# Will this change to a Trainium2 kernel pass its check?

The kernel runs 3 model parts in a row (mamba780, stable3, mt5d) on the 8 cores of one Trainium2 chip. It is written with Tile and Bass and kept as a source tree under src/, which a build step joins into one file. The check builds it, runs it in the instruction-level simulator with the race detector on, and compares the outputs with a reference. The source before the change passes.

## The change

~~~diff
--- a/src/mt5d/ffn.py
+++ b/src/mt5d/ffn.py
@@ -17,9 +17,9 @@
     nc.vector.tensor_tensor(out=g1[:], in0=ps[:, 2:, :], in1=roots, op=ALU.mult)
     d["hid"] = kit.sbuf("d.hid", [128, 2, T], BF16)
     nc.vector.scalar_tensor_tensor(out=d["hid"][:], in0=g3[:], scalar=0.5, in1=g1[:], op0=ALU.mult, op1=ALU.mult)
-def send_hidden(kit, d):
+def send_hidden(kit, d, *more):
     d["every"] = kit.sbuf("d.all", [128, 8, 2 * T], BF16)
-    gather(kit, (d["every"][:], d["hid"][:].rearrange("p i t -> p (i t)"), "R p c -> S p R c"))
+    gather(kit, (d["every"][:], d["hid"][:].rearrange("p i t -> p (i t)"), "R p c -> S p R c"), *more)
 def down(kit, d):
     every = d["every"]
     ps = kit.bank(1, "d_down", [T, OUT])
--- a/src/mt5d/memory.py
+++ b/src/mt5d/memory.py
@@ -21,7 +21,7 @@
 def values(kit, d, r):
     if r == 0:
         d["vm"] = kit.sbuf("d.vm", [128, RT, MINE], BF16)
-    ps = kit.bank((3, 6, 7)[r % 3], f"vm_ps{r}", [128, MINE])
+    ps = kit.bank(2 + r % 3, f"vm_ps{r}", [128, MINE])
     over_k(kit, ps[:], [d["memT"][:, k, 128 * r : 128 * r + 128] for k in range(KD)], [d["w_cv"][:, k, :] for k in range(KD)])
     (kit.nc.vector.tensor_copy if r % 2 else kit.nc.scalar.copy)(d["vm"][:, r, :], ps[:])
 
--- a/src/mt5d/plan.py
+++ b/src/mt5d/plan.py
@@ -31,8 +31,8 @@
     **{f"d.g{i}": (WIN + 17472 + 768 * i, 768) for i in range(4)},
     "d.junk": (WIN + 20544, 768),
     "d.R": (WIN + 21312, 384),
-    "d.all": (ACTS, 3072),
-    "d.all2": (ACTS + 3072, 3072),
+    "d.all": (V1, 3072),
+    "d.all2": (V1 + 3072, 3072),
     "d.small": (_A, 512),
     "d.gain_rows": (ACTS + 19936, 1536),
 }
--- a/src/schedule.py
+++ b/src/schedule.py
@@ -63,13 +63,11 @@
     qkv.fresh(kit, s)
     attention(kit, s, d)
     memory.transposed(kit, d)
-    memory.keys(kit, d, 0)
-    warm_bank(kit, 4, 4)
+    warm_bank(kit, 4, 6)
     stable_out.output(kit, s, 0)
     gather(kit, stable_out.send_y(kit, s, 0))
-    memory.keys(kit, d, 1)
-    for r in range(5):
-        memory.values(kit, d, r)
+    for half in range(2):
+        memory.keys(kit, d, half)
 def attention(kit, s, d):
     for name in ("S", "G", "P", "pn", "dg"):
         s[name] = {}
@@ -119,8 +117,9 @@
     selfattn.softmax(kit, d)
     selfattn.mixed(kit, d)
     stream.send_heads(kit, d, "d.all")
-    stable_out.output(kit, s, 1)
-    warm_bank(kit, 2, 10)
+    for r in range(5):
+        memory.values(kit, d, r)
+    warm_bank(kit, 2, 8)
     kit.stream.hold(stream.add_heads(kit, d, d["w_o"]))
     mt5d_loads.outward(kit, d, "co")
     out.store(kit, y0[:, :1536])
@@ -132,8 +131,9 @@
     cross.queries(kit, d)
     warm_bank(kit, 3, 2)
     cross.attend(kit, d)
-    stream.send_heads(kit, d, "d.all2", stable_out.send_y(kit, s, 1))
-    warm_bank(kit, 2, 20)
+    stream.send_heads(kit, d, "d.all2")
+    stable_out.output(kit, s, 1)
+    warm_bank(kit, 2, 4)
     stream.add_heads(kit, d, d["w_co"])
     warm_bank(kit, 2, 4)
     stream.turned(kit, d, stream.copied(kit, d), "g_m")
@@ -142,7 +142,7 @@
     ffn.project(kit, d)
     stream.roots_row(kit, d)
     ffn.hidden(kit, d)
-    ffn.send_hidden(kit, d)
+    ffn.send_hidden(kit, d, stable_out.send_y(kit, s, 1))
     warm_bank(kit, 2, 20)
     ffn.down(kit, d)
     stable_out.store(kit, s, 1)
~~~

## Review

The diff moves d.all and d.all2 from ACTS to V1 in src/mt5d/plan.py and reorders src/schedule.py. This look reads plan.py from its first line: which tiles are placed at ACTS, V1, WIN and _A?

~~~text
$ cat -n src/mt5d/plan.py | sed -n '1,60p'
1	from src.common.plan import ACTS, KT0, KT1, KT2, V0, V1, V2, WIN
2	_A = ACTS + 23328
3	SBUF = {
4	    "d.mem": (KT0 + 20480, 7680),
5	    "d.memT": (KT1 + 20480, 7680),
6	    "d.w_ck": (KT0 + 28160, 2304),
7	    "d.w_cv": (KT0 + 30464, 2304),
8	    "d.kmT": (KT1 + 28160, 3840),
9	    "d.vm": (V2 + 15360, 1920),
10	    "d.w_q": (V2, 2304),
11	    "d.w_k": (V2 + 2304, 2304),
12	    "d.w_v": (V2 + 4608, 2304),
13	    "d.w_cq": (V2 + 6912, 2304),
14	    "d.w_gu": (V2 + 9216, 6144),
15	    "d.w_o": (KT2, 12288),
16	    "d.w_co": (KT2 + 12288, 12288),
17	    "d.w_down": (V0, 3072),
18	    "d.down": (V0 + 3072, 192),
19	    "d.downs": (V0 + 3264, 1536),
20	        "d.xn": (WIN + 3072, 1536),
21	    "d.hT": (WIN + 4608, 1152),
22	    "d.qT": (WIN + 5760, 576),
23	    "d.kT": (WIN + 6336, 576),
24	    "d.v": (WIN + 6912, 384),
25	    "d.s": (WIN + 7296, 1152),
26	    "d.p": (WIN + 8448, 3840),
27	    "d.pT": (WIN + 12288, 2880),
28	    "d.mixT": (WIN + 15168, 384),
29	    "d.hid": (WIN + 15552, 384),
30	    "d.y": (WIN + 15936, 1536),
31	    **{f"d.g{i}": (WIN + 17472 + 768 * i, 768) for i in range(4)},
32	    "d.junk": (WIN + 20544, 768),
33	    "d.R": (WIN + 21312, 384),
34	    "d.all": (ACTS, 3072),
35	    "d.all2": (ACTS + 3072, 3072),
36	    "d.small": (_A, 512),
37	    "d.gain_rows": (ACTS + 19936, 1536),
38	}
~~~

The plan lists the d tiles with V0, V2, KT0 to KT2, WIN and ACTS as bases from src/common/plan.py; V1 is imported there and, among its 38 lines, carries no d tile. This look greps src/ for V1 and V0: what are their offsets and which tiles of other plans lie in V1?

~~~text
$ grep -rnE '\b(V0|V1|V2|ACTS|WIN)\b' src
src/stable3/plan.py:1:from src.common.plan import ACTS, KT0, KT1, KT2, V0, V1, V2, WIN
src/stable3/plan.py:3:_A = ACTS + 6880
src/stable3/plan.py:12:    **{f"s.k{i}": (V1 + PIECE * i, PIECE) for i in range(4)},
src/stable3/plan.py:13:    **{f"s.k{4 + i}": (V0 + PIECE * i, PIECE) for i in range(4)},
src/stable3/plan.py:14:    **{f"s.k{8 + i}": (V2 + PIECE * i, PIECE) for i in range(4)},
src/stable3/plan.py:15:    "s.w_v": (V1, 12800),
src/stable3/plan.py:16:    **{f"s.win{i}": (WIN + 4096 * i, 4096) for i in range(3)},
src/stable3/plan.py:17:    "s.pm": (WIN + 12288, 4096),
src/stable3/plan.py:18:    "s.qwin": (WIN + 16512, 7136),
src/stable3/plan.py:20:    **{f"s.v{i}": (at, 4 * PIECE) for i, at in enumerate((V0, V1, KT1))},
src/stable3/plan.py:23:    "s.all": (ACTS, 6144),
src/stable3/plan.py:25:    "s.every1": (V2, 3584),
src/stable3/plan.py:35:    "s.diag1": (ACTS + 17472, 256),
src/stable3/plan.py:36:    "s.diag2": (ACTS + 23840, 256),
src/mamba780/plan.py:1:from src.common.plan import ACTS, KT0, KT1, V2
src/mamba780/plan.py:23:    "m.w_o": (V2, 9216),
src/mamba780/plan.py:24:    "m.fade": (V2 + 9216, 3072),
src/mamba780/plan.py:25:    "m.link": (V2 + 12288, 1536),
src/mamba780/plan.py:26:    "m.mix": (V2 + 13824, 1536),
src/mamba780/plan.py:27:    "m.sq": (V2 + 15360, 768),
src/mamba780/plan.py:28:    "m.pay": (V2 + 16128, 800),
src/mamba780/plan.py:29:    "m.y": (V2 + 16928, 384),
src/mamba780/plan.py:30:    "m.xres": (V2 + 17312, 384),
src/mamba780/plan.py:31:    "m.all": (ACTS, 6176),
src/mamba780/plan.py:32:    "m.small": (ACTS + 6176, 704),
src/common/plan.py:2:WIN, V0, V1, V2, ACTS, END = 102400, 127168, 147648, 168128, 188608, 212800
src/common/plan.py:16:    "others": (WIN + 23744, 1024),
src/mt5d/plan.py:1:from src.common.plan import ACTS, KT0, KT1, KT2, V0, V1, V2, WIN
src/mt5d/plan.py:2:_A = ACTS + 23328
src/mt5d/plan.py:9:    "d.vm": (V2 + 15360, 1920),
src/mt5d/plan.py:10:    "d.w_q": (V2, 2304),
src/mt5d/plan.py:11:    "d.w_k": (V2 + 2304, 2304),
src/mt5d/plan.py:12:    "d.w_v": (V2 + 4608, 2304),
src/mt5d/plan.py:13:    "d.w_cq": (V2 + 6912, 2304),
src/mt5d/plan.py:14:    "d.w_gu": (V2 + 9216, 6144),
src/mt5d/plan.py:17:    "d.w_down": (V0, 3072),
src/mt5d/plan.py:18:    "d.down": (V0 + 3072, 192),
src/mt5d/plan.py:19:    "d.downs": (V0 + 3264, 1536),
src/mt5d/plan.py:20:        "d.xn": (WIN + 3072, 1536),
src/mt5d/plan.py:21:    "d.hT": (WIN + 4608, 1152),
(55 lines in all)
~~~

The grep shows V1 = 147648 and V0 = 127168, with s.k0 to s.k3, s.w_v and one s.v tile of src/stable3/plan.py in V1, and s.all at ACTS. This look reads the whole of src/stable3/plan.py: how large are those pieces, and what lies at ACTS and V2?

~~~text
$ cat -n src/stable3/plan.py | sed -n '1,50p'
1	from src.common.plan import ACTS, KT0, KT1, KT2, V0, V1, V2, WIN
2	PIECE = 5120
3	_A = ACTS + 6880
4	SBUF = {
5	    "s.kT0": (KT0, 32768),
6	    "s.kT1": (KT1, 32768),
7	    "s.kT2": (KT2, 32768),
8	    "s.w_q": (KT2, 12800),
9	    "s.w_k": (KT2 + 12800, 12800),
10	    "s.xn": (KT2 + 25600, 3072),
11	    "s.hT": (KT2 + 28672, 3840),
12	    **{f"s.k{i}": (V1 + PIECE * i, PIECE) for i in range(4)},
13	    **{f"s.k{4 + i}": (V0 + PIECE * i, PIECE) for i in range(4)},
14	    **{f"s.k{8 + i}": (V2 + PIECE * i, PIECE) for i in range(4)},
15	    "s.w_v": (V1, 12800),
16	    **{f"s.win{i}": (WIN + 4096 * i, 4096) for i in range(3)},
17	    "s.pm": (WIN + 12288, 4096),
18	    "s.qwin": (WIN + 16512, 7136),
19	    "s.pick": (KT2 + 25600, 3072),
20	    **{f"s.v{i}": (at, 4 * PIECE) for i, at in enumerate((V0, V1, KT1))},
21	    "s.w_next": (KT0, 6144),
22	    "s.w_rest": (KT0 + 6144, 14336),
23	    "s.all": (ACTS, 6144),
24	    "s.y0": (_A, 5120),
25	    "s.every1": (V2, 3584),
26	    "s.q": (_A + 5120, 640),
27	    "s.k": (_A + 5760, 640),
28	    "s.v": (_A + 6400, 640),
29	    "s.knT": (_A + 7040, 768),
30	    "s.vn": (_A + 7808, 480),
31	    "s.turn": (_A + 8288, 768),
32	    "s.raw": (_A + 9056, 512),
33	    "s.p": (_A + 9568, 1024),
34	    "s.diag0": (_A + 8288, 256),
35	    "s.diag1": (ACTS + 17472, 256),
36	    "s.diag2": (ACTS + 23840, 256),
37	    "s.o": (_A + 10848, 160),
38	    "s.mixT": (_A + 11008, 768),
39	    "s.res": (_A + 11776, 640),
40	    "s.y0_": (_A + 12416, 192),
41	    "s.y1_": (_A + 12608, 448),
42	    "s.every0": (_A + 13056, 1536),
43	    "s.rows": (_A + 14592, 1024),
44	    "s.turn_row": (_A + 15616, 64),
45	    "s.small": (_A + 15680, 768),
46	}
~~~

The listing gives 5120 bytes for each of s.k0 to s.k3, 12800 for s.w_v and 20480 for s.v1, all in the V1 region. This look reads lines 50-129 of src/schedule.py, around its first two hunks in the diff: in which order do stable_out.output, the gathers and the sends stand?

~~~text
$ cat -n src/schedule.py | sed -n '50,129p'
50	    kit.stream.hold(norm.normed(kit, s, y0))
51	    for name in "kv":
52	        loads.projection(kit, s, name)
53	    loads.keys(kit, s, 4, 12)
54	    norm.residual(kit, s, y0)
55	    qkv.picks(kit, s)
56	    warm_bank(kit, 5, 3)
57	    qkv.project(kit, s, "q")
58	    qkv.turned(kit, s, "q")
59	    qkv.project(kit, s, "k")
60	    qkv.queries(kit, s)
61	    qkv.turned(kit, s, "k")
62	    qkv.project(kit, s, "v")
63	    qkv.fresh(kit, s)
64	    attention(kit, s, d)
65	    memory.transposed(kit, d)
66	    memory.keys(kit, d, 0)
67	    warm_bank(kit, 4, 4)
68	    stable_out.output(kit, s, 0)
69	    gather(kit, stable_out.send_y(kit, s, 0))
70	    memory.keys(kit, d, 1)
71	    for r in range(5):
72	        memory.values(kit, d, r)
73	def attention(kit, s, d):
74	    for name in ("S", "G", "P", "pn", "dg"):
75	        s[name] = {}
76	    s["mixT"] = kit.sbuf("s.mixT", [80, 4, 96], BF16)
77	    scores.scores(kit, s, 0)
78	    keys.units(kit, s, 32, 36)
79	    loads.values(kit, s, 1)
80	    mt5d_loads.memory(kit, d)
81	    mt5d_loads.heads(kit, d, "ck", "cv")
82	    scores.softmax(kit, s, 0)
83	    warm_bank(kit, 0, 8)
84	    keys.units(kit, s, 36, 64)
85	    loads.values(kit, s, 0)
86	    values.spread(kit, s, 0)
87	    scores.scores(kit, s, 1)
88	    loads.values(kit, s, 2)
89	    for part in range(2):
90	        loads.out_weights(kit, s, part)
91	    keys.units(kit, s, 64, 68)
92	    scores.softmax(kit, s, 1)
93	    warm_bank(kit, 0, 8)
94	    keys.units(kit, s, 68, 82)
95	    values.spread(kit, s, 1)
96	    keys.units(kit, s, 82, 96)
97	    mt5d_loads.heads(kit, d, "q", "k", "v", "cq")
98	    scores.scores(kit, s, 2)
99	    scores.softmax(kit, s, 2)
100	    for block in range(2):
101	        values.summed(kit, s, block)
102	    values.spread(kit, s, 2)
103	    values.summed(kit, s, 2)
104	    stable_out.gather_mix(kit, s)
105	def mt5d(kit, s, d, y0):
106	    y1 = s["every0"][:].rearrange("p r c -> p (r c)")
107	    stream.turned(kit, d, y1, "g_a")
108	    kit.stream.hold(d["hT_done"])
109	    mt5d_loads.outward(kit, d, "o")
110	    mt5d_loads.hidden(kit, d)
111	    mt5d_loads.down(kit, d)
112	    stream.roots(kit, d, [y1[:, :384], y1[:, 384:]])
113	    warm_bank(kit, 4, 3)
114	    selfattn.project(kit, d)
115	    stream.roots_row(kit, d)
116	    stream.begin(kit, d, y1)
117	    selfattn.scores(kit, d)
118	    warm_bank(kit, 1, 10)
119	    selfattn.softmax(kit, d)
120	    selfattn.mixed(kit, d)
121	    stream.send_heads(kit, d, "d.all")
122	    stable_out.output(kit, s, 1)
123	    warm_bank(kit, 2, 10)
124	    kit.stream.hold(stream.add_heads(kit, d, d["w_o"]))
125	    mt5d_loads.outward(kit, d, "co")
126	    out.store(kit, y0[:, :1536])
127	    stable_out.store(kit, s, 0)
128	    warm_bank(kit, 2, 3)
129	    stream.turned(kit, d, stream.copied(kit, d), "g_c")
~~~

src/stable3/plan.py puts s.all at ACTS for 6144 bytes, over both old d.all places, and s.every1 at V2; the printed part of schedule.py puts output(1) after send_heads d.all. This look greps those names: where is s.all created and read by the output parts?

~~~text
$ grep -rnE 's\.all|s\.v|s\.y0|w_rest|w_next|every|def output|def send_y|def store|stable_out|def gather|def bank|def warm_bank|kit\.bank|PSUM|def sbuf|banks' src
src/stable3/norm.py:9:    flat = kit.bank(5, "affine_t", [128, RUN, 2 * KD // RUN], BF16)
src/stable3/norm.py:14:    turn = kit.bank(4, "turn_ps", [128, 2, TURN])
src/stable3/norm.py:39:        flats.append(kit.bank(third, f"s_x_t{third}", [128, RUN, 128], BF16))
src/stable3/values.py:9:        wide = kit.bank(quarter % 2, f"spread_ps{i}{quarter}", [128, 4, 128])
src/stable3/values.py:19:    out = kit.bank(5, f"o_ps{i}", [128, SIDES, E])
src/stable3/values.py:35:    flat = kit.bank(4, f"o_t{i}", [E, 1, 128], BF16)
src/stable3/plan.py:20:    **{f"s.v{i}": (at, 4 * PIECE) for i, at in enumerate((V0, V1, KT1))},
src/stable3/plan.py:21:    "s.w_next": (KT0, 6144),
src/stable3/plan.py:22:    "s.w_rest": (KT0 + 6144, 14336),
src/stable3/plan.py:23:    "s.all": (ACTS, 6144),
src/stable3/plan.py:24:    "s.y0": (_A, 5120),
src/stable3/plan.py:25:    "s.every1": (V2, 3584),
src/stable3/plan.py:28:    "s.v": (_A + 6400, 640),
src/stable3/plan.py:30:    "s.vn": (_A + 7808, 480),
src/stable3/plan.py:40:    "s.y0_": (_A + 12416, 192),
src/stable3/plan.py:42:    "s.every0": (_A + 13056, 1536),
src/stable3/scores.py:9:    out = s["S"][i] = kit.bank(2, f"s_ps{i}", [128, STEPS, H * CHUNKS])
src/stable3/scores.py:10:    gram = s["G"][i] = kit.bank(4, f"gram_ps{i}", [128, 128])
src/stable3/loads.py:21:    tile = kit.sbuf(f"s.v{block}", [128, GROUPS, STEPS * E], BF16)
src/stable3/qkv.py:13:    ps = s["ps"][name] = kit.bank({"q": 3, "k": 4, "v": 6}[name], f"{name}_ps", [B, H, E])
src/stable3/qkv.py:27:    qT = kit.bank(0, "q_t", [E, H, B], BF16)
src/stable3/qkv.py:37:    kT = kit.bank(1, "kn_t", [E, H, B], BF16)
src/stable3/qkv.py:40:    v = kit.sbuf("s.v", [B, H, E], BF16)
src/stable3/qkv.py:42:    vn = kit.bank(5, "vn_ps", [128, BLOCKS, E])
src/stable3/qkv.py:46:    s["vn"] = kit.sbuf("s.vn", [128, BLOCKS, E], BF16)
src/stable3/out.py:5:def gather_mix(kit, s):
src/stable3/out.py:6:    s["all"] = kit.sbuf("s.all", [E, 8, H, B], BF16)
src/stable3/out.py:8:def output(kit, s, part):
src/stable3/out.py:9:    name, width, at = (("w_next", NEXT, 0), ("w_rest", REST, NEXT))[part]
src/stable3/out.py:10:    every, w = s["all"], s[name]
src/stable3/out.py:11:    ps = kit.bank(2 + part, f"y1_ps{part}", [B, width])
src/stable3/out.py:12:    last = over_k(kit, ps[:], [every[:, k // H, k % H, :] for k in range(32)], [w[:, k, :] for k in range(32)])
src/stable3/out.py:16:def send_y(kit, s, part):
src/stable3/out.py:17:    s[f"every{part}"] = kit.sbuf(f"s.every{part}", [B, 8, (NEXT, REST)[part]], BF16)
src/stable3/out.py:18:    return s[f"every{part}"][:], s[f"y{part}"][:], "R p c -> S p R c"
src/stable3/out.py:19:def store(kit, s, part):
src/stable3/out.py:21:    kit.nc.sync.dma_start(out=kit.outs[1][:, lo : lo + 8 * width], in_=s[f"every{part}"][:].rearrange("p r c -> p (r c)"))
src/stable3/keys.py:12:def units(kit, s, first, last, engines="vs", banks=(3, 6, 7)):
src/stable3/keys.py:14:    ring = [kit.bank(bank, f"k_t{first}_{bank}", [128, UNIT, 128]) for bank in banks[: last - first]]
src/stable3/keys.py:18:    keys = {id(tile): tile for tile, _ in places.values()}
(122 lines in all)
~~~

The grep shows s.all made in gather_mix at out.py:6 and read by output(kit, s, part) at out.py:10-12, in bank 2 + part, while the listing was cut at 40 of 122 lines, so mt5d and kit lines stayed unseen. This look reads src/mt5d/stream.py, called in the diff: how are d.all and d.all2 filled, read and banked?

~~~text
$ cat -n src/mt5d/stream.py | sed -n '1,80p'
1	from src.common import norms
2	from src.common.exchange import gather
3	from src.common.matmul import over_k, transposes
4	from src.common.types import ALU, BF16, F32
5	from src.mt5d.config import EPS, KD, PAIRS, D, T
6	HALF = D // 2
7	def small(kit, name, width, at, dtype=F32):
8	    return kit.sbuf("d.small", [128, width], dtype, part=at)
9	def begin(kit, d, x):
10	    d["x"] = kit.bank(6, "d_stream", [T, 2, 512])[:, :, :HALF]
11	    for i in range(2):
12	        kit.nc.tensor.matmul(d["x"][:, i, :], lhsT=kit.consts.ident[:T, :T], rhs=x[:, HALF * i : HALF * i + HALF], start=True, stop=True)
13	def halves(d):
14	    return [d["x"][:, i, :] for i in range(2)]
15	def turned(kit, d, x, gain):
16	    nc = kit.nc
17	    d["hT"] = kit.sbuf("d.hT", [128, KD, T], BF16)
18	    flat = kit.bank(0, "d_x_t", [128, KD, 128], BF16)
19	    cols = x.rearrange("t (p k) -> t k p", k=KD)
20	    d["hT_done"] = transposes(kit, flat[:, :, :], [cols[:, k, :] for k in range(KD)], kit.consts.ident)
21	    for k0, k1 in ((0, 3), (3, KD)):
22	        scale = d[gain][:, k0:k1].unsqueeze(2).to_broadcast([128, k1 - k0, T])
23	        nc.vector.tensor_tensor(out=d["hT"][:, k0:k1, :], in0=flat[:, k0:k1, :T], in1=scale, op=ALU.mult)
24	def roots(kit, d, parts):
25	    ms, rs = small(kit, "ms", 2, 96)[:T, :], small(kit, "rs", 1, 128)[:T, :]
26	    junk = kit.sbuf("d.junk", [T, HALF], BF16)
27	    norms.mean_square_act(kit, parts, junk[:], [ms[:, 0:1], ms[:, 1:2]], D)
28	    norms.inverse_root(kit, rs, ms[:, 0:1], EPS, ms[:, 1:2])
29	    d["rs"] = rs
30	def roots_row(kit, d):
31	    ps = kit.bank(5, "d_roots", [128, T])
32	    d["R"] = kit.sbuf("d.R", [128, T], F32)
33	    kit.nc.tensor.matmul(ps[:], lhsT=d["rs"].to_broadcast([T, 128]), rhs=kit.consts.ident32[:T, :T], start=True, stop=True)
34	    kit.nc.scalar.copy(d["R"][:], ps[:])
35	def copied(kit, d):
36	    x = kit.sbuf("d.xn", [T, D], BF16)
37	    for i, part in enumerate(halves(d)):
38	        kit.nc.vector.tensor_copy(x[:, HALF * i : HALF * i + HALF], part)
39	    return x[:]
40	def head_rows(h):
41	    return slice(64 * (h % 2), 64 * (h % 2) + 64), h // 2
42	def across(kit, bank, w, right, width):
43	    ps = kit.bank(bank, f"across{bank}", [128, 2, width])
44	    for slot, (lo, n) in enumerate(((0, 128), (128, 64))):
45	        over_k(kit, ps[:n, slot, :], [w[:, k, lo : lo + n] for k in range(KD)], right)
46	    return ps
47	def split(kit, out, ps, scale=None):
48	    nc, width = kit.nc, ps.shape[2]
49	    if scale is None:
50	        nc.vector.tensor_copy(out[:, 0::2, :], ps[:64, :, :])
51	        nc.scalar.copy(out[:, 1, :], ps[64:, 0, :])
52	    else:
53	        nc.vector.tensor_tensor(out=out[:, 0::2, :], in0=ps[:64, :, :], in1=scale[:64, :].unsqueeze(1).to_broadcast([64, 2, width]), op=ALU.mult)
54	        nc.vector.tensor_tensor(out=out[:, 1, :], in0=ps[64:, 0, :], in1=scale[64:, :], op=ALU.mult)
55	def take(kit, d, out):
56	    d["mixT"] = kit.sbuf("d.mixT", [128, 2, T], BF16)
57	    kit.nc.gpsimd.memset(d["mixT"][64:, 1, :], 0.0)
58	    kit.nc.vector.tensor_copy(d["mixT"][:, 0, :], out[:, 0, :])
59	    kit.nc.scalar.copy(d["mixT"][:64, 1, :], out[:64, 1, :])
60	def send_heads(kit, d, place, *more):
61	    d["every"] = kit.sbuf(place, [128, 8, 2 * T], BF16)
62	    gather(kit, (d["every"][:], d["mixT"][:].rearrange("p s t -> p (s t)"), "R p c -> S p R c"), *more)
63	def add_heads(kit, d, w):
64	    every = d["every"]
65	    left = [every[:, 2 * i, :T] for i in range(PAIRS)] + [every[:64, 2 * i, T:] for i in range(PAIRS)]
66	    for half, out in enumerate(halves(d)):
67	        cols = slice(HALF * half, HALF * half + HALF)
68	        step = over_k(kit, out, left, [w[:, 0, i, cols] for i in range(PAIRS)] + [w[:64, 1, i, cols] for i in range(PAIRS)], first=False)
69	    return step
~~~

The cut listing left the kit lines unseen. This look greps the definitions of gather, sbuf, bank, warm_bank and hold and each import of gather in src/: in which files do the tile pools and the exchange lie?

~~~text
$ grep -rnE 'def (gather|sbuf|bank|warm_bank|hold|over_k|tile|release|copied|normed)|import .*gather|def .*(send|recv|exchange|flip|sem)|gather\(' src
src/main.py:10:def tile_stack_mamba780_stable3_mt5d_kernel(tc, ins, outs):
src/stable3/norm.py:24:def normed(kit, s, y0):
src/stable3/out.py:1:from src.common.exchange import gather
src/stable3/out.py:5:def gather_mix(kit, s):
src/stable3/out.py:7:    gather(kit, (s["all"][:].rearrange("e r h b -> e r (h b)"), s["mixT"][:].rearrange("e h b -> e (h b)"), "R p c -> S p R c"))
src/stable3/out.py:16:def send_y(kit, s, part):
src/mamba780/intake.py:67:def normed(kit, m):
src/mamba780/out.py:2:from src.common.exchange import gather
src/mamba780/out.py:20:def gather_mix(kit, m):
src/mamba780/out.py:22:    gather(kit, (m["all"][:], m["pay"][:], "R p c -> S p R c"))
src/mamba780/out.py:23:def gather_y(kit, m, y0):
src/mamba780/out.py:24:    gather(kit, (y0.rearrange("p (r c) -> p r c", r=8), m["y"][:], "R p c -> S p R c"))
src/schedule.py:2:from src.common.exchange import gather
src/schedule.py:69:    gather(kit, stable_out.send_y(kit, s, 0))
src/common/kit.py:12:    def sbuf(self, name, shape, dtype, part=0):
src/common/kit.py:14:    def bank(self, number, name, shape, *dtype):
src/common/arena.py:15:    def sbuf(self, name, shape, dtype, part=0):
src/common/arena.py:20:    def bank(self, number, name, shape, dtype=F32):
src/common/stream.py:9:    def hold(self, step):
src/common/matmul.py:1:def over_k(kit, out, left, right, first=True, last=True):
src/common/matmul.py:17:def warm_bank(kit, bank, times):
src/common/exchange.py:2:def gather(kit, *sends):
src/mt5d/stream.py:2:from src.common.exchange import gather
src/mt5d/stream.py:35:def copied(kit, d):
src/mt5d/stream.py:60:def send_heads(kit, d, place, *more):
src/mt5d/stream.py:62:    gather(kit, (d["every"][:], d["mixT"][:].rearrange("p s t -> p (s t)"), "R p c -> S p R c"), *more)
src/mt5d/ffn.py:1:from src.common.exchange import gather
src/mt5d/ffn.py:20:def send_hidden(kit, d):
src/mt5d/ffn.py:22:    gather(kit, (d["every"][:], d["hid"][:].rearrange("p i t -> p (i t)"), "R p c -> S p R c"))
src/mt5d/ffn.py:30:    gather(kit, (d["downs"][:], mine[:], "R p c -> S p R c"))
~~~

In the printed stream.py send_heads makes d.all with kit.sbuf and fills it by gather at lines 60-62, and add_heads reads it at 63-69. This look reads src/common/arena.py: what does sbuf do when a new tile covers an older one such as s.all?

~~~text
$ cat -n src/common/arena.py | sed -n '1,70p'
1	from math import prod
2	from src.common.types import F32, PSUM, SIZE
3	BANK = 2048
4	SBUF_BYTES = 212_800
5	class Arena:
6	    def __init__(self, tc, stack, *plans):
7	        self.plan = {}
8	        for plan in plans:
9	            for name, (at, size) in plan.items():
10	                assert name not in self.plan, name
11	                assert at % 32 == 0 and at + size <= SBUF_BYTES, (name, at, size)
12	                self.plan[name] = (at, size)
13	        self.bytes = stack.enter_context(tc.tile_pool(name="arena", bufs=1))
14	        self.banks = stack.enter_context(tc.tile_pool(name="banks", bufs=1, space=PSUM))
15	    def sbuf(self, name, shape, dtype, part=0):
16	        at, size = self.plan[name]
17	        need = prod(shape[1:]) * SIZE[dtype]
18	        assert part + need <= size, (name, part, need, size)
19	        return self.bytes.tile(list(shape), dtype, name=name.replace(".", "_"), offset=at + part)
20	    def bank(self, number, name, shape, dtype=F32):
21	        assert prod(shape[1:]) * SIZE[dtype] <= BANK * (8 - number), (name, shape)
22	        return self.banks.tile(list(shape), dtype, name=name, offset=number * BANK)
~~~

The grep pointed to gather(kit, *sends) at src/common/exchange.py:2, which the change now calls with two sends in ffn.send_hidden and one in send_heads for d.all2. This look reads that file: which semaphores, counts and waits does a gather use, and does the number of sends matter?

~~~text
$ cat -n src/common/exchange.py | sed -n '1,60p'
1	ALL = [list(range(8))]
2	def gather(kit, *sends):
3	    with kit.tc.collective(replica_groups=ALL, shared_outs=[every for every, _, _ in sends], sems=len(sends)) as link:
4	        due = [link.remote_dma_broadcast_einops(every, mine, remote_sem=came, repeat=how) for came, (every, mine, how) in zip(link.sems, sends)]
5	        for came, inc, (every, _, _) in zip(link.sems, due, sends):
6	            link.wait_inc(came, inc, acquire=[every])
~~~

Arena places each tile at a fixed offset and exchange.py passes one semaphore per send to tc.collective, lines 3-6; what a late read of a covered tile does is not shown there. This look greps src/mt5d for bank and across calls: which PSUM banks could meet vm_ps in 2 to 4 and y1_ps1 in 3?

~~~text
$ grep -rnE 'bank\(|across\(|^def |d\["vm"\]|d\["memT"\]' src/mt5d
src/mt5d/selfattn.py:6:def project(kit, d):
src/mt5d/selfattn.py:9:    q_ps = across(kit, 1, d["w_q"], right, T)
src/mt5d/selfattn.py:12:    k_ps = across(kit, 2, d["w_k"], right, T)
src/mt5d/selfattn.py:14:    v_ps = d["v_ps"] = kit.bank(3, "d_v", [T, MINE])
src/mt5d/selfattn.py:16:def scores(kit, d):
src/mt5d/selfattn.py:21:    s_ps = d["s_ps"] = kit.bank(4, "d_s", [T, H, T])
src/mt5d/selfattn.py:24:def softmax(kit, d):
src/mt5d/selfattn.py:38:def mixed(kit, d):
src/mt5d/selfattn.py:40:    flat = kit.bank(5, "d_p_t", [T, H, T], BF16)
src/mt5d/selfattn.py:44:    out = kit.bank(1, "d_mix", [128, 2, T])
src/mt5d/cross.py:7:def queries(kit, d):
src/mt5d/cross.py:9:    split(kit, d["qT"], across(kit, 1, d["w_cq"], [d["hT"][:, k, :] for k in range(KD)], T))
src/mt5d/cross.py:10:def scores(kit, d, h):
src/mt5d/cross.py:11:    s = d["cs"][h] = kit.bank(2 + 2 * (h % 2), f"d_cs{h}", [T, SRC])
src/mt5d/cross.py:14:def tops(kit, d, h):
src/mt5d/cross.py:19:def exponents(kit, d, h):
src/mt5d/cross.py:23:def weights(kit, d, h):
src/mt5d/cross.py:26:    flat = kit.bank(0, f"d_cp_t{h}", [128, RT, 128], BF16)
src/mt5d/cross.py:31:    over_k(kit, d["cmix"][rows, slot, :], [d["vm"][:, r, E * h : E * h + E] for r in range(RT)], [pT[:, r, :] for r in range(RT)])
src/mt5d/cross.py:32:def attend(kit, d):
src/mt5d/cross.py:42:    d["cmix"] = kit.bank(1, "d_cmix", [128, 2, T])
src/mt5d/stream.py:7:def small(kit, name, width, at, dtype=F32):
src/mt5d/stream.py:9:def begin(kit, d, x):
src/mt5d/stream.py:10:    d["x"] = kit.bank(6, "d_stream", [T, 2, 512])[:, :, :HALF]
src/mt5d/stream.py:13:def halves(d):
src/mt5d/stream.py:15:def turned(kit, d, x, gain):
src/mt5d/stream.py:18:    flat = kit.bank(0, "d_x_t", [128, KD, 128], BF16)
src/mt5d/stream.py:24:def roots(kit, d, parts):
src/mt5d/stream.py:30:def roots_row(kit, d):
src/mt5d/stream.py:31:    ps = kit.bank(5, "d_roots", [128, T])
src/mt5d/stream.py:35:def copied(kit, d):
src/mt5d/stream.py:40:def head_rows(h):
src/mt5d/stream.py:42:def across(kit, bank, w, right, width):
src/mt5d/stream.py:43:    ps = kit.bank(bank, f"across{bank}", [128, 2, width])
src/mt5d/stream.py:47:def split(kit, out, ps, scale=None):
src/mt5d/stream.py:55:def take(kit, d, out):
src/mt5d/stream.py:60:def send_heads(kit, d, place, *more):
src/mt5d/stream.py:63:def add_heads(kit, d, w):
src/mt5d/memory.py:4:def transposed(kit, d):
src/mt5d/memory.py:5:    d["memT"] = kit.sbuf("d.memT", [128, KD, SRC], BF16)
(65 lines in all)
~~~

The lines show d_v in bank 3 and d_s in 4, made before send_heads, and d_cs from bank 2 and 4 in cross; the list was cut at 40 of 65, with ffn.py unseen. exchange.py left the peer handshake open. This look greps docs/ for it: are shared_outs and placed tiles guarded?

~~~text
$ grep -rnE 'shared_outs|offset=|overlap.*(tile|slot)|(tile|slot).*overlap|last (use|read|reader)|releas.*(tile|slot)' docs
(library or docs, not printed)
~~~

The grep answered in part: docs/trainium-docs/programming-models/02-tile.md, lines 48 and 87, says that a placed tile's first write waits for the last use of the tiles written before it on the same bytes, and names shared_outs among the places where the signal that allows peer writes can list the tile. This look reads lines 40-95 there: does the wait cover late readers, and which case ends in a cycle?

~~~text
$ cat -n docs/trainium-docs/programming-models/02-tile.md | sed -n '40,95p'
(library or docs, not printed)
~~~

By line 48 of 02-tile.md, the first write of a placed tile waits for the last use of the tiles written before it on the same bytes; line 62 says that the compile ends in a deadlock when a single instruction takes input from a tile and puts its output into a different one placed over those bytes, and line 63 names a further case, with blocks, If and loops. Lines 13-15 of out.py, ffn.py banks and the library side of tc.collective stay unread. Does the changed kernel pass?

## Verdict

1. The change moves d.all and d.all2 to V1, runs output(1) after the d.all2 send, sends s.y1 with the hidden rows, and puts memory.values in banks 2 to 4.
2. s.all (stable3/plan.py:23) covers both old places, so the old d.all gather had to wait for output(1), by 02-tile.md:48. Now s.all stays live through d.all2, but V1 to V1+6144 lies outside ACTS. This cycle, the risk that weighs most, does not form.
3. V1 held s.k0 to s.k3, s.w_v and s.v1. The values.spread and summed calls (schedule.py:86-103) precede mt5d; line 48 orders the local reuse, and shared_outs (exchange.py:3; 02-tile.md:87) lists the tiles for peer writes.
4. s.every1 at V2 lies on part of the bytes of d.w_q and d.w_k, read in selfattn.py:9-12, before the hidden send. d.w_gu starts at V2+9216, past 3584.
5. Banks 2 to 4 held across2, d_v and d_s, made before send_heads; d_cs comes later. d_stream stays in banks 6 and 7. d.vm is written before cross.py:31 reads it.
6. gather takes one semaphore per send and passes each to wait_inc with that send's own increment and tile (exchange.py:3-6), so two sends in ffn are counted separately.
7. Open: lines 13-15 of output in out.py, ffn.py banks, and the inner handshake of tc.collective. Each likely holds.

Forecast: passes.

## The check

~~~text
tile_stack_mamba780_stable3_mt5d.py: 39 modules, 1342 lines
Relative error of output 0 in the simulator: 3.911e-03
Relative error of output 1 in the simulator: 4.927e-03
Relative error of output 2 in the simulator: 7.617e-03
1 passed
~~~

## What the pass rests on

The check answered the question: 1 passed, with errors of 3.911e-03, 4.927e-03 and 7.617e-03. The plan puts d.w_down at V0. This look reads src/mt5d/ffn.py, left open before: where is d.w_down read, and which banks does ffn take?

~~~text
$ cat -n src/mt5d/ffn.py | sed -n '1,45p'
1	from src.common.exchange import gather
2	from src.common.matmul import over_k
3	from src.common.pointwise import gelu2
4	from src.common.types import ALU, BF16, F32
5	from src.mt5d.config import HID, KD, OUT, D, T
6	from src.mt5d.stream import HALF, halves
7	def project(kit, d):
8	    ps = d["gu"] = kit.bank(1, "d_gu", [128, 4, T])
9	    for i in range(4):
10	        over_k(kit, ps[:, i, :], [d["w_gu"][:, k, 128 * i : 128 * i + 128] for k in range(KD)], [d["hT"][:, k, :] for k in range(KD)])
11	def hidden(kit, d):
12	    nc, ps = kit.nc, d["gu"]
13	    g0, g1, g2, g3 = (kit.sbuf(f"d.g{i}", [128, 2, T], F32) for i in range(4))
14	    roots = d["R"][:].unsqueeze(1).to_broadcast([128, 2, T])
15	    nc.vector.tensor_tensor(out=g0[:], in0=ps[:, :2, :], in1=roots, op=ALU.mult)
16	    gelu2(kit, g3[:], g0[:], g1[:], g2[:])
17	    nc.vector.tensor_tensor(out=g1[:], in0=ps[:, 2:, :], in1=roots, op=ALU.mult)
18	    d["hid"] = kit.sbuf("d.hid", [128, 2, T], BF16)
19	    nc.vector.scalar_tensor_tensor(out=d["hid"][:], in0=g3[:], scalar=0.5, in1=g1[:], op0=ALU.mult, op1=ALU.mult)
20	def send_hidden(kit, d, *more):
21	    d["every"] = kit.sbuf("d.all", [128, 8, 2 * T], BF16)
22	    gather(kit, (d["every"][:], d["hid"][:].rearrange("p i t -> p (i t)"), "R p c -> S p R c"), *more)
23	def down(kit, d):
24	    every = d["every"]
25	    ps = kit.bank(1, "d_down", [T, OUT])
26	    over_k(kit, ps[:], [every[:, k // 2, T * (k % 2) : T * (k % 2) + T] for k in range(16)], [d["w_down"][:, k, :] for k in range(16)])
27	    mine = kit.sbuf("d.down", [T, OUT], BF16)
28	    kit.nc.vector.tensor_copy(mine[:], ps[:])
29	    d["downs"] = kit.sbuf("d.downs", [T, 8, OUT], BF16)
30	    gather(kit, (d["downs"][:], mine[:], "R p c -> S p R c"))
31	def finish(kit, d):
32	    nc = kit.nc
33	    y, downs = kit.sbuf("d.y", [T, D], BF16), d["downs"][:].rearrange("p r c -> p (r c)")
34	    for half, out in enumerate(halves(d)):
35	        cols = slice(HALF * half, HALF * half + HALF)
36	        nc.vector.tensor_tensor(out=y[:, cols], in0=out, in1=downs[:, cols], op=ALU.add)
37	        nc.sync.dma_start(out=kit.outs[2][:, cols], in_=y[:, cols])
~~~

ffn.py:26 reads d.w_down, and d_gu and d_down take bank 1; mt5d_loads.down, at schedule.py:111, stands before send_heads. This look greps src/mt5d for w_down and for the load functions: which line makes d.w_down?

~~~text
$ grep -rnE 'w_down|d\.\{|def (down|outward|hidden|heads|memory)\b|dma_start' src/mt5d
src/mt5d/plan.py:17:    "d.w_down": (V0, 3072),
src/mt5d/ffn.py:11:def hidden(kit, d):
src/mt5d/ffn.py:23:def down(kit, d):
src/mt5d/ffn.py:26:    over_k(kit, ps[:], [every[:, k // 2, T * (k % 2) : T * (k % 2) + T] for k in range(16)], [d["w_down"][:, k, :] for k in range(16)])
src/mt5d/ffn.py:37:        nc.sync.dma_start(out=kit.outs[2][:, cols], in_=y[:, cols])
src/mt5d/loads.py:8:        kit.nc.gpsimd.dma_start(out=d["gain_rows"][i : i + 1, :], in_=kit.ins["mt5d_" + name][:].rearrange("(one n) -> one n", one=1))
src/mt5d/loads.py:17:def memory(kit, d):
src/mt5d/loads.py:19:def heads(kit, d, *names):
src/mt5d/loads.py:23:def outward(kit, d, name):
src/mt5d/loads.py:27:def hidden(kit, d):
src/mt5d/loads.py:31:def down(kit, d):
src/mt5d/loads.py:32:    w = kit.ins["mt5d_w_down"][:, :].rearrange("(k p) n -> p k n", p=128)
src/mt5d/loads.py:33:    d["w_down"] = kit.stream.fetch("d.w_down", [128, 16, OUT], w, BF16)
~~~

loads.py:33 fetches d.w_down, called at schedule.py:111 before send_heads at 121, and ffn.py:26 reads it. The queue behind stream.fetch was not shown. This run places d.all at V0, on those bytes: does the kernel still get through?

The choice of V1 guards d.all from sharing bytes with a tile that is filled before the first send_heads and still needed after it. d.w_down is such a tile: it is fetched before that gather and read by ffn.down at ffn.py:26. With d.all at V0 the gather must wait for that last read, while ffn.down needs d.every and, through the stream, the result of add_heads, which reads the gather's own output. The waits close a cycle, so the kernel should deadlock.

~~~diff
--- a/src/mt5d/plan.py
+++ b/src/mt5d/plan.py
@@ -31,7 +31,7 @@
     **{f"d.g{i}": (WIN + 17472 + 768 * i, 768) for i in range(4)},
     "d.junk": (WIN + 20544, 768),
     "d.R": (WIN + 21312, 384),
-    "d.all": (V1, 3072),
+    "d.all": (V0, 3072),
     "d.all2": (V1 + 3072, 3072),
     "d.small": (_A, 512),
     "d.gain_rows": (ACTS + 19936, 1536),
~~~

The build likely ends in a deadlock of Tile's scheduler: d.all should wait for the slot of d.w_down, whose last reader in ffn.down waits for data that the d.all gather must deliver first.

~~~text
tile_stack_mamba780_stable3_mt5d.py: 39 modules, 1342 lines
E   concourse.bass_interp.DeadlockException: Deadlock detected!
E   Tile d_all_2398 (needed by I-2399, InstRemoteDMABroadcastHostgenTriggerAnt from src/common/exchange.py:3) is waiting for a slot of tag 'offset=127168 bytes=3072 bufs=1 align_bytes=32' of pool 'arena' (bufs=1); all of that tag's slots are held by d_w_down_2294.
E   If the tiles on a line above must be live at the same time, raise bufs= for their tag or give some of them another tag.
E   If tiles on the same bytes must be live at the same time, give one of them other bytes, for example with offset= or a larger ring window.
Core 0 deadlocked waiting for tile slot d_all_2398 (space=SB, bytes=393216, tag=Some("offset=127168 bytes=3072 bufs=1 align_bytes=32_arena_95")) in I-2399
(cores stuck: [0]; every core's waits and its program are in check.log)
1 failed
~~~

## Why

The change moves output(1), a reader of s.all, behind both send_heads calls, and moves d.all and d.all2 off the bytes of s.all into V1. By 02-tile.md, the first write of a tile placed with offset= waits for the last use of the tiles written before it on the same bytes. The check passed with d.all in V1. With d.all alone moved to V0, Tile's scheduler reported a deadlock at the build: d.all waited for the slot of d.w_down, which ffn.down reads. No run isolates the late output(1), the new banks of memory.values or the second send in send_hidden. In these runs, d.all held on bytes whose older tiles' last readers did not need its data, and failed on those of d.w_down, whose last reader needs what add_heads makes from d.all.

Read before the verdict: src/mt5d/plan.py:1-60, src/stable3/plan.py:1-50, src/schedule.py:50-129, src/mt5d/stream.py:1-80, src/common/arena.py:1-70, src/common/exchange.py:1-60, docs/trainium-docs/programming-models/02-tile.md:40-95.
